# Will this change to a Trainium2 kernel pass its check?

The kernel runs 3 model parts in a row (gpt2xl, stablelm, starcoder3) on the 8 cores of one Trainium2 chip. It is written with Tile and Bass and kept as a source tree under src/, which a build step joins into one file. The check builds it, runs it in the instruction-level simulator with the race detector on, and compares the outputs with a reference. The source before the change passes.

## The change

~~~diff
--- a/src/common/arena.py
+++ b/src/common/arena.py
@@ -2,26 +2,34 @@
 from src.phases import INDEX
 LIMIT = 207 * 1024
 class Item:
-    def __init__(self, name, elements, dtype, first, last, bufs=1, traced=None):
+    def __init__(self, name, elements, dtype, first, last, bufs=1):
         self.name, self.bufs = name, bufs
-        self.traced = INDEX[traced or first]
         self.each = (elements * size_of(dtype) + 31) // 32 * 32
         self.nbytes = self.each * bufs
         self.first, self.last = INDEX[first], INDEX[last]
 def meet(a, b):
-    early, late = sorted((a, b), key=lambda i: (i.traced, i.first))
-    return early.last >= late.first
-def place(items):
-    offsets, done = {}, []
-    for it in sorted(items, key=lambda i: (-(i.last - i.first + 1) * i.nbytes, i.name)):
+    return a.first <= b.last and b.first <= a.last
+def first_fit(items):
+    offsets, done, height = {}, [], 0
+    for it in items:
         at = 0
         for other in sorted((o for o in done if meet(o, it)), key=lambda o: offsets[o.name]):
             if at + it.nbytes <= offsets[other.name]:
                 break
             at = max(at, offsets[other.name] + other.nbytes)
-        assert at + it.nbytes <= LIMIT, f"no room for {it.name}: {at} + {it.nbytes}"
         offsets[it.name] = at
+        height = max(height, at + it.nbytes)
         done.append(it)
+    return height, offsets
+def place(items):
+    tries = []
+    for weight in (0, 1, 2, 4, 8, 16, 64):
+        order = sorted(items, key=lambda i: (-(i.last - i.first + weight) * i.nbytes, i.name))
+        tries.append(first_fit(order))
+        order = sorted(items, key=lambda i: (-(i.last - i.first + 1) // (weight + 1), -i.nbytes, i.name))
+        tries.append(first_fit(order))
+    height, offsets = min(tries, key=lambda t: t[0])
+    assert height <= LIMIT, f"the plan needs {height} bytes a partition"
     return offsets
 class Arena:
     def __init__(self, tc, stack, items):
--- a/src/gpt2xl/attend.py
+++ b/src/gpt2xl/attend.py
@@ -6,11 +6,10 @@
     pieces = range(0, n, WIDE)
     high = k.arena.tile("high", [PARTS, 4, 2], F32)
     for h in range(4):
-        rows = heads.rows(h)
         for piece, a in enumerate(pieces):
             b = min(a + WIDE, n)
             ps = k.arena.acc()
-            nc.tensor.matmul(ps[:, : b - a], heads.q[h][rows, at], heads.k[h][rows, a:b], start=True, stop=b < n)
+            nc.tensor.matmul(ps[:, : b - a], heads.q[h][:, at], heads.k[h][:, a:b], start=True, stop=b < n)
             if b == n:
                 nc.tensor.matmul(ps[:, b - a - PARTS : b - a], c.ident[:], c.mask_qk[:], start=False, stop=True)
             nc.vector.tensor_reduce(high[:, h, piece : piece + 1], ps[:, : b - a], axis=ROW, op=ALU.max)
--- a/src/gpt2xl/finish.py
+++ b/src/gpt2xl/finish.py
@@ -6,12 +6,13 @@
         self.k, self.chunk, self.own = k, chunk, own
         self.total = k.arena.tile(chunk.name("total"), [PARTS, chunk.width], BF16)
         self.y = k.arena.tile(chunk.name("y0"), [PARTS, chunk.width], BF16)
-    def reduce(self, part):
+    def pull(self, part):
         turns = self.chunk.turns
         pull(self.k, [
             reduce(self.total[t::turns], part[:, t, :], "R (S p) (g c) -> S (g p) c", g=self.chunk.groups)
             for t in range(turns)
         ])
+    def add(self):
         self.k.nc.vector.tensor_add(self.y[:], self.total[:], self.own.x1[:])
     def store(self):
         k, chunk = self.k, self.chunk
--- a/src/gpt2xl/plan.py
+++ b/src/gpt2xl/plan.py
@@ -40,19 +40,18 @@
         Item("ln2_tail_temp", PARTS, F32, "proj0", "down0"),
     ]
     out += [Item(f"w_up{b}", 4 * UP, BF16, "qkv0", "up1") for b in range(3)]
-    out += [Item(f"w_down{i}", 2 * D, BF16, "qkv1", "down1", traced="qkv0") for i in range(3)]
+    out += [Item(f"w_down{i}", 2 * D, BF16, "qkv0", "down1") for i in range(3)]
     return out + [Item(f"{n}{h}", T, BF16, "ln1", "att1") for n in "qk" for h in range(4)]
-LIVES = (("qkv1", "proj0", "up0", "down0", "up1"), ("att1", "proj1", "up1", "down1", "out3"))
-def of_chunk(c, att, proj, up, down, end):
+LIVES = (("qkv1", "proj0", "att1", "up0", "down0", "up1"), ("att1", "proj1", "down0", "up1", "down1", "out3"))
+def of_chunk(c, att, proj, norm, up, down, end):
     n = c.n
-    after_norm = "up0" if c.index == 0 else "up1"
     rows = [
-        ("avg", PARTS, F32, "ln1", proj), ("x_own", c.width, BF16, "ln1", proj), ("x1", c.width, F32, proj, end),
+        ("avg", PARTS, F32, "ln1", norm), ("x_own", c.width, BF16, "ln1", proj), ("x1", c.width, F32, proj, end),
         ("hT", KT * c.tokens, BF16, "ln1", "qkv0" if c.index == 0 else "qkv1"),
         ("send_pair", CORES * n, BF16, att, proj), ("send_rest", CORES * n, BF16, att, proj),
         ("mix_pair", CORES * n, BF16, att, proj), ("mix_third", (CORES + 1) * n, BF16, att, proj),
-        ("mix_shared", n, BF16, "ln1", proj), ("h2_own", MAIN_KT * n, BF16, proj, after_norm),
-        ("h2_own_tail", 4 * n, BF16, proj, after_norm), ("h2", CORES * MAIN_KT * n, BF16, proj, up),
+        ("mix_shared", n, BF16, "ln1", proj), ("h2_own", MAIN_KT * n, BF16, norm, up),
+        ("h2_own_tail", 4 * n, BF16, norm, up), ("h2", CORES * MAIN_KT * n, BF16, norm, up),
         ("h2_tail", CORES * n, BF16, "ln1", up), ("hidden", len(UP_TILES) * c.tokens, BF16, up, down),
         ("part", c.turns * D, BF16, down, end), ("total", c.width, BF16, down, end), ("y0", c.width, BF16, down, end),
     ]
--- a/src/schedule.py
+++ b/src/schedule.py
@@ -80,9 +80,11 @@
         )
         with scope("att0"):
             first = chain(attend.all_maxima(k, FIRST, heads), attend.Mix(k, FIRST, heads, self.swap[0].sources()).run())
-            drain(weave(chain(take(values, 2), norm.flip(rows, self.hT[1], 256)), take(first, 3)))
-            drain(weave(chain(keys, values), first, (1, 2)))
+            drain(weave(norm.flip(rows, self.hT[1], 256), take(first, 3)))
+            drain(weave(keys, first, (1, 3)))
             self.swap[0].run()
+        with scope("max1"):
+            drain(weave(values, attend.all_maxima(k, SECOND, heads), (1, 3)))
     def second_chunk(self):
         k, scope, heads = self.k, self.k.nc.named_scope, self.heads
         own = self.own
@@ -92,23 +94,28 @@
             self.small.rows3.rotation()
             drain(project(k, FIRST, self.wo, self.swap[0], own[0]))
         self.w2 = load2.Weights(k)
-        k.stream.issue(*self.w2.in_loads(), *self.w2.down_loads())
-        attention = chain(attend.all_maxima(k, SECOND, heads), attend.Mix(k, SECOND, heads, self.swap[1].sources()).run())
+        k.stream.issue(*self.w2.in_loads()[:3])
+        attention = attend.Mix(k, SECOND, heads, self.swap[1].sources()).run()
         with scope("att1"):
-            drain(take(attention, 1))
+            drain(take(attention, 2))
             rows = self.norm2[0].rows(own[0].x1)
-            drain(take(attention, 2))
+            drain(take(attention, 8))
             self.norm2[0].flip(rows, self.small.groups)
             self.norm2[0].share()
             drain(attention)
-            self.swap[1].run()
+            wait = self.swap[1].run()
         self.finish = [Finish(k, c, o) for c, o in zip(CHUNKS, own)]
         self.mlp = [mlp.Mlp(k, c, self.w, n, self.small.later) for c, n in zip(CHUNKS, self.norm2)]
+        k.stream.issue(*self.w2.in_loads()[3:], *self.w2.down_loads())
         with scope("up0"):
             self.mlp[0].prepare()
             drain(self.mlp[0].up())
         with scope("proj1"):
             drain(project(k, SECOND, self.wo, self.swap[1], own[1]))
+        self.w3, self.cache = load3.Weights(k), Cache(k)
+        k.stream.issue(*self.w3.in_loads())
+        for pair in range(2):
+            self.cache.load_keys(pair)
         with scope("down0"):
             down = self.mlp[0].down()
             drain(take(down, 1))
@@ -124,28 +131,26 @@
         with scope("up1"):
             self.mlp[1].prepare()
             up = self.mlp[1].up()
-            self.finish[0].reduce(self.mlp[0].part)
+            self.finish[0].pull(self.mlp[0].part)
+            self.finish[0].add()
             drain(take(up, 3))
             rows = self.stable.rows(self.finish[0].y)
             drain(take(up, 1))
             self.stable.flip(rows, self.small)
-            wait = self.stable.share()
-            self.w3 = load3.Weights(k)
-            self.cache = Cache(k)
-            first, *rest = self.w3.in_loads()
-            k.stream.issue(first, after=wait)
-            k.stream.issue(*rest)
-            self.raw = [self.cache.load_keys(pair) for pair in range(6)]
-            k.stream.issue(self.cache.value_load(), *self.w3.o_loads())
+            self.stable.share()
+            drain(take(up, 1))
+            drain(self.cache.turn_and_load((0, 1)))
             self.finish[0].store()
             drain(up)
         with scope("gate2"):
             self.w2.pad()
-            drain(self.mlp2.gate_up())
+            k.stream.issue(self.cache.value_load())
+            drain(weave(self.mlp2.gate_up(), self.cache.turn_and_load((2, 3)), (2, 2)))
         self.finish[0].write(k.nc.scalar)
         self.finish2.residual(self.finish[0].every)
         with scope("down2"):
-            drain(self.mlp2.down())
+            k.stream.issue(*self.w3.o_loads())
+            drain(weave(self.mlp2.down(), self.cache.turn_and_load((4, 5)), (2, 1)))
     def last(self):
         k, scope = self.k, self.k.nc.named_scope
         with scope("down1"):
@@ -164,18 +169,21 @@
             own = qkv3.project(k, self.w3, self.norm3.h, self.small.rows3)
             new = qkv3.NewRows(k, own)
             drain(down)
-            self.finish[1].reduce(self.mlp[1].part)
-            self.finish[1].store()
-        with scope("cache3"):
-            for pair in range(6):
-                drain(self.cache.flip(pair, self.raw[pair]))
         with scope("turn3"):
             qkv3.turn(k, new, self.small.rows3, self.pad, self.cache.keys)
+            self.finish[1].pull(self.mlp[1].part)
         with scope("att3"):
-            own = attend3.run(k, self.pad, self.cache, new)
-        self.finish[1].write(k.nc.scalar)
+            attend = attend3.Attend(k, self.pad, self.cache, new)
+            steps = attend.run()
+            drain(take(steps, 1))
+            self.finish[1].add()
+            self.finish[1].store()
+            drain(steps)
         with scope("out3"):
-            out3.run(k, own, self.w3, self.small.rows3, x)
+            every, wait = out3.share(k, attend.own)
+            y = out3.project(k, every, self.w3, self.small.rows3, x)
+            self.finish[1].write(k.nc.sync)
+            out3.store(k, y)
 def run(k):
     p = Program(k)
     x = p.start()
--- a/src/stablelm/plan.py
+++ b/src/stablelm/plan.py
@@ -14,8 +14,8 @@
         Item("h2s_dup48", OWN, BF16, "up1", "gate2"),
         Item("h2s", CORES * MAIN_KT * OWN, BF16, "up1", "gate2"),
         Item("h2s_mixed", CORES * OWN, BF16, "up1", "gate2"),
-        Item("w_in2_dup", 3 * 2 * HID, BF16, "up0", "gate2", traced="att1"),
-        Item("w_in2_mixed", 2 * HID, BF16, "up0", "gate2", traced="att1"),
+        Item("w_in2_dup", 3 * 2 * HID, BF16, "up0", "gate2"),
+        Item("w_in2_mixed", 2 * HID, BF16, "up0", "gate2"),
         Item("tanh2", T, F32, "gate2", "gate2", bufs=2),
         Item("silu2", T, F32, "gate2", "gate2", bufs=2),
         Item("hidden2", (TILES + 1) * TURNS * PARTS, BF16, "up1", "down2"),
@@ -24,6 +24,6 @@
         Item("y1", COL, BF16, "down2", "qkv3"),
     ]
     out += [Item(f"w_in2_{b}", 4 * 2 * HID, BF16, "att1", "gate2") for b in range(3)]
-    out += [Item(f"w_down2_{i}", 3 * D, BF16, "up0", "down2", traced="att1") for i in range(2)]
+    out += [Item(f"w_down2_{i}", 3 * D, BF16, "up0", "down2") for i in range(2)]
     return out + [Item("n2_" + n, s, F32, "up1", "up1") for n, s in (("bn", 12), ("a", 2), ("b", 2), ("stats", 4), ("stats_newton", 4))]
 
--- a/src/starcoder3/attend.py
+++ b/src/starcoder3/attend.py
@@ -54,21 +54,24 @@
     out = k.arena.tile("mix3", [PARTS, PARTS], BF16)
     nc.vector.tensor_scalar_mul(out[rows, :], ps[rows, 0:PARTS], reciprocal)
     return out
-def run(k, pad, cache, new):
-    nc = k.nc
-    own = k.arena.tile("mix3_own", [PARTS, HEADS, SEQS], BF16)
-    for first in range(0, PAIRS, BATCH):
-        pairs = range(first, min(first + BATCH, PAIRS))
-        count = len(pairs) * SLOT
-        rows = slice(0, count)
-        tiles = scores(k, pairs, pad, cache.keys)
-        p, reciprocal = softmax(k, rows, tiles)
-        pt = flip(k, count, p)
-        m = mix(k, pairs, pt, cache, new, reciprocal, rows)
-        ps = k.arena.flip()
-        nc.tensor.transpose(ps[:, 0:count], m[rows, :], k.consts.ident[0:count, 0:count])
-        for j, pair in enumerate(pairs):
-            b, g = pair // KV, pair % KV
-            nc.vector.tensor_copy(own[:, g * GROUP : (g + 1) * GROUP, b], ps[:, j * SLOT : j * SLOT + GROUP])
-    return own
+class Attend:
+    def __init__(self, k, pad, cache, new):
+        self.k, self.pad, self.cache, self.new = k, pad, cache, new
+        self.own = k.arena.tile("mix3_own", [PARTS, HEADS, SEQS], BF16)
+    def run(self):
+        k, nc = self.k, self.k.nc
+        for first in range(0, PAIRS, BATCH):
+            pairs = range(first, min(first + BATCH, PAIRS))
+            count = len(pairs) * SLOT
+            rows = slice(0, count)
+            tiles = scores(k, pairs, self.pad, self.cache.keys)
+            p, reciprocal = softmax(k, rows, tiles)
+            pt = flip(k, count, p)
+            m = mix(k, pairs, pt, self.cache, self.new, reciprocal, rows)
+            ps = k.arena.flip()
+            nc.tensor.transpose(ps[:, 0:count], m[rows, :], k.consts.ident[0:count, 0:count])
+            for j, pair in enumerate(pairs):
+                b, g = pair // KV, pair % KV
+                nc.vector.tensor_copy(self.own[:, g * GROUP : (g + 1) * GROUP, b], ps[:, j * SLOT : j * SLOT + GROUP])
+            yield
 
--- a/src/starcoder3/cache.py
+++ b/src/starcoder3/cache.py
@@ -4,19 +4,18 @@
 PER_BANK = 8
 class Cache:
     def __init__(self, k):
-        self.k = k
+        self.k, self.raw = k, {}
         self.keys = k.arena.tile("k_t", [PARTS, PAIRS, PAST + 4], BF16)
         self.values = k.arena.tile("v3", [PARTS, PAIRS, TILES, PARTS], BF16)
     def _source(self, name, pair):
         return self.k.ins["starcoder3_" + name][pair // KV, pair % KV].rearrange("(p t) e -> p t e", t=TILES)
-    def load_keys(self, pair):
-        raw = self.k.arena.tile("k_raw", [PARTS, TILES, PARTS], BF16)
-        self.k.stream.issue(Load([raw], [(raw[:], self._source("k_past", pair))]))
-        return raw
+    def load_keys(self, pair, after=None):
+        self.raw[pair] = raw = self.k.arena.tile("k_raw", [PARTS, TILES, PARTS], BF16)
+        self.k.stream.issue(Load([raw], [(raw[:], self._source("k_past", pair))]), after=after)
     def value_load(self):
         return Load([self.values], [(self.values[:, pair], self._source("v_past", pair)) for pair in range(PAIRS)])
-    def flip(self, pair, raw):
-        k, nc = self.k, self.k.nc
+    def flip(self, pair):
+        k, nc, raw = self.k, self.k.nc, self.raw[pair]
         for a in range(0, TILES, PER_BANK):
             n = min(PER_BANK, TILES - a)
             ps = k.arena.flip()
@@ -25,4 +24,9 @@
             copy = nc.vector.tensor_copy if a else nc.scalar.copy
             copy(self.keys[:, pair, a * PARTS : (a + n) * PARTS], ps[:, 0 : n * PARTS])
             yield
+    def turn_and_load(self, pairs):
+        for pair in pairs:
+            yield from self.flip(pair)
+            if pair + 2 < PAIRS:
+                self.load_keys(pair + 2)
 
--- a/src/starcoder3/out.py
+++ b/src/starcoder3/out.py
@@ -11,10 +11,12 @@
     x = k.arena.tile("x3", [B, QC], BF16)
     nc.scalar.dma_start(x[:], wide[:, ds(k.rank * QC, QC)])
     return x
-def run(k, own, w, small, x):
+def share(k, own):
+    every = k.arena.tile("mix3_every", [PARTS, CORES, HEADS, SEQS], BF16)
+    wait = exchange(k, [gather(every[:].rearrange("p r h b -> p r (h b)"), own[:].rearrange("p h b -> p (h b)"), "R p f -> S p R f")])
+    return every, wait
+def project(k, every, w, small, x):
     nc = k.nc
-    every = k.arena.tile("mix3_every", [PARTS, CORES, HEADS, SEQS], BF16)
-    exchange(k, [gather(every[:].rearrange("p r h b -> p r (h b)"), own[:].rearrange("p h b -> p (h b)"), "R p f -> S p R f")])
     mix = k.arena.tile("mix3_t", [PARTS, HEADS, B], BF16)
     nc.vector.tensor_copy(mix[:].rearrange("p h (r b) -> p r h b", r=CORES), every[:])
     ps = k.arena.acc()
@@ -24,7 +26,9 @@
     nc.tensor.matmul(ps[0:B, 0:QC], small.ones[:], small.row(QC + 2 * KC, QC), start=False, stop=True)
     y = k.arena.tile("y2_own", [B, QC], BF16)
     nc.vector.tensor_tensor(y[:], ps[0:B, 0:QC], x[:], ALU.add)
+    return y
+def store(k, y):
     out = k.arena.tile("y2", [B, CORES, QC], BF16)
     exchange(k, [gather(out[:], y[:], "R p c -> S p R c")])
-    nc.sync.dma_start(k.outs[2][:, :].rearrange("s (r c) -> s r c", r=CORES), out[:])
+    k.nc.sync.dma_start(k.outs[2][:, :].rearrange("s (r c) -> s r c", r=CORES), out[:])
 
--- a/src/starcoder3/plan.py
+++ b/src/starcoder3/plan.py
@@ -9,13 +9,13 @@
         Item("cos_sin", 2, BF16, "ln1", "qkv3"),
         Item("turn_m", PARTS, BF16, "ln1", "qkv3"),
         Item("turn_s", PARTS, BF16, "ln1", "qkv3"),
-        *[Item(f"w_q3_{i}", KT // 2 * QC, BF16, "gate2", "qkv3", traced="up1") for i in range(2)],
-        Item("w_k3", KT * KC, BF16, "gate2", "qkv3", traced="up1"),
-        Item("w_v3", KT * KC, BF16, "gate2", "qkv3", traced="up1"),
-        *[Item(f"w_o3_{i}", HEADS // 2 * QC, BF16, "down2", "out3", traced="up1") for i in range(2)],
-        Item("k_raw", TILES * PARTS, BF16, "down2", "att3", bufs=PAIRS, traced="up1"),
-        Item("k_t", PAIRS * (PAST + 4), BF16, "qkv3", "att3"),
-        Item("v3", PAIRS * TILES * PARTS, BF16, "gate2", "att3", traced="up1"),
+        *[Item(f"w_q3_{i}", KT // 2 * QC, BF16, "down0", "qkv3") for i in range(2)],
+        Item("w_k3", KT * KC, BF16, "down0", "qkv3"),
+        Item("w_v3", KT * KC, BF16, "down0", "qkv3"),
+        *[Item(f"w_o3_{i}", HEADS // 2 * QC, BF16, "down2", "out3") for i in range(2)],
+        Item("k_raw", TILES * PARTS, BF16, "down0", "down2", bufs=2),
+        Item("k_t", PAIRS * (PAST + 4), BF16, "up1", "att3"),
+        Item("v3", PAIRS * TILES * PARTS, BF16, "gate2", "att3"),
         Item("n3_rows", PREV // 4, BF16, "down1", "down1"),
         Item("n3_temp", 16 * ODD, F32, "down1", "down1"),
         Item("h3_own", KT * ODD, BF16, "down1", "qkv3"),
~~~

## Review

The change rewrites placement in src/common/arena.py and moves loads and exchanges in src/schedule.py. How does the arena turn the plan into tiles, and what orders a new tile after the old one on the same bytes?

~~~text
$ cat -n src/common/arena.py | sed -n '1,80p'
1	from src.common.types import BANK, BF16, F32, PARTS, size_of
2	from src.phases import INDEX
3	LIMIT = 207 * 1024
4	class Item:
5	    def __init__(self, name, elements, dtype, first, last, bufs=1, traced=None):
6	        self.name, self.bufs = name, bufs
7	        self.traced = INDEX[traced or first]
8	        self.each = (elements * size_of(dtype) + 31) // 32 * 32
9	        self.nbytes = self.each * bufs
10	        self.first, self.last = INDEX[first], INDEX[last]
11	def meet(a, b):
12	    early, late = sorted((a, b), key=lambda i: (i.traced, i.first))
13	    return early.last >= late.first
14	def place(items):
15	    offsets, done = {}, []
16	    for it in sorted(items, key=lambda i: (-(i.last - i.first + 1) * i.nbytes, i.name)):
17	        at = 0
18	        for other in sorted((o for o in done if meet(o, it)), key=lambda o: offsets[o.name]):
19	            if at + it.nbytes <= offsets[other.name]:
20	                break
21	            at = max(at, offsets[other.name] + other.nbytes)
22	        assert at + it.nbytes <= LIMIT, f"no room for {it.name}: {at} + {it.nbytes}"
23	        offsets[it.name] = at
24	        done.append(it)
25	    return offsets
26	class Arena:
27	    def __init__(self, tc, stack, items):
28	        self.items = {i.name: i for i in items}
29	        assert len(self.items) == len(items)
30	        self.offsets = place(items)
31	        self.pool = stack.enter_context(tc.sbuf_pool(name="arena", bufs=1))
32	        self.psum = stack.enter_context(tc.psum_pool(name="psum", bufs=2))
33	    def tile(self, name, shape, dtype):
34	        item, elements = self.items[name], 1
35	        for d in shape[1:]:
36	            elements *= d
37	        used = (elements * size_of(dtype) + 31) // 32 * 32
38	        assert used == item.each or (used < item.each and item.bufs == 1), (name, shape)
39	        return self.pool.tile(list(shape), dtype, name=name, tag=name, bufs=item.bufs, offset=self.offsets[name])
40	    def acc(self):
41	        return self.psum.tile([PARTS, BANK // 4], F32, name="acc", tag="acc", bufs=6)
42	    def flip(self, dtype=BF16):
43	        return self.psum.tile([PARTS, BANK // size_of(dtype)], dtype, name="flip" + str(size_of(dtype)), tag="flip", bufs=2)
~~~

Nothing printed yet answers the order question. What is the program order in src/schedule.py before the change?

~~~text
$ cat -n src/schedule.py | sed -n '1,80p'
1	from src.common.types import BF16, PARTS
2	from src.common.weave import chain, run as drain, take, weave
3	from src.gpt2xl import attend, load, mlp, qkv
4	from src.gpt2xl.config import CHUNKS, KT, LAST
5	from src.gpt2xl.finish import Finish
6	from src.gpt2xl.ln1 import Norm, load_x
7	from src.gpt2xl.project import Norm2, project
8	from src.gpt2xl.swap import Swap
9	from src.small import SmallInputs
10	from src.stablelm import load as load2
11	from src.stablelm.finish import Finish as Finish2
12	from src.stablelm.mlp import Mlp as Mlp2
13	from src.stablelm.norm import Norm as NormStable
14	from src.starcoder3 import attend as attend3
15	from src.starcoder3 import load as load3
16	from src.starcoder3 import out as out3
17	from src.starcoder3 import qkv as qkv3
18	from src.starcoder3.cache import Cache
19	from src.starcoder3.norm import Norm as Norm3
20	FIRST, SECOND = CHUNKS
21	class Program:
22	    def __init__(self, k):
23	        self.k = k
24	    def start(self):
25	        k, g = self.k, self.k.nc.gpsimd
26	        small = self.small = SmallInputs(k)
27	        k.stream.issue(*small.first_loads(), queue=k.nc.scalar)
28	        self.att = load.Attention(k)
29	        x = [load_x(k, t) for t in range(2)]
30	        k.stream.issue(self.att.load("q"), self.att.load("k"))
31	        self.hT = [k.arena.tile(c.name("hT"), [PARTS, KT, c.tokens], BF16) for c in CHUNKS]
32	        for t in self.hT:
33	            g.memset(t[LAST:PARTS, KT - 1, :], 0.0)
34	        self.wo = load.Out(k)
35	        self.wo.pad()
36	        self.heads = qkv.Heads(k)
37	        k.consts.masks()
38	        self.swap = [Swap(k, c) for c in CHUNKS]
39	        for s in self.swap:
40	            s.prepare()
41	        self.own = [load.OwnRows(k, c) for c in CHUNKS]
42	        return x
43	    def prepare(self):
44	        k = self.k
45	        self.norm2 = [Norm2(k, c) for c in CHUNKS]
46	        self.stable = NormStable(k)
47	        self.norm3 = Norm3(k)
48	        for n in (*self.norm2, self.stable, self.norm3):
49	            n.prepare()
50	        self.w = load.Mlp(k)
51	        self.w.pad()
52	        self.finish2 = Finish2(k)
53	        self.finish2.prepare()
54	        self.pad = qkv3.query_pad(k)
55	    def first_norm(self, x):
56	        k, scope, heads, att = self.k, self.k.nc.named_scope, self.heads, self.att
57	        with scope("ln1"):
58	            norm = Norm(k, self.small.first)
59	            rows = norm.pair([t[:] for t in x])
60	            x = [load_x(k, t) for t in (2, 3)]
61	            k.stream.issue(att.load("v"))
62	            self.small.first.flip()
63	            drain(norm.flip(rows, self.hT[0], 0))
64	            rows = norm.pair([t[:] for t in x])
65	            x = [load_x(k, t) for t in (4, 5)]
66	            k.stream.issue(*self.wo.loads())
67	            k.stream.issue(*(o.load() for o in self.own), *self.small.later_loads())
68	        with scope("qkv0"):
69	            drain(qkv.project_qk(k, FIRST, att.q, self.hT[0], heads, heads.q, self.small.first, "b_q"))
70	            drain(qkv.project_qk(k, FIRST, att.key, self.hT[0], heads, heads.k, self.small.first, "b_k"))
71	            drain(norm.flip(rows, self.hT[1], 0))
72	            drain(qkv.project_v(k, FIRST, att.v, self.hT[0], heads, self.small.value_bias))
73	            rows = norm.pair([t[:] for t in x])
74	        self.prepare()
75	        k.stream.issue(*self.w.up_loads(), *self.w.down_loads())
76	        values = qkv.project_v(k, SECOND, att.v, self.hT[1], heads, self.small.value_bias)
77	        keys = chain(
78	            qkv.project_qk(k, SECOND, att.q, self.hT[1], heads, heads.q, self.small.first, "b_q"),
79	            qkv.project_qk(k, SECOND, att.key, self.hT[1], heads, heads.k, self.small.first, "b_k"),
80	        )
~~~

What is the rest of the program order in src/schedule.py before the change, from the second chunk to the end?

~~~text
$ cat -n src/schedule.py | sed -n '80,159p'
80	        )
81	        with scope("att0"):
82	            first = chain(attend.all_maxima(k, FIRST, heads), attend.Mix(k, FIRST, heads, self.swap[0].sources()).run())
83	            drain(weave(chain(take(values, 2), norm.flip(rows, self.hT[1], 256)), take(first, 3)))
84	            drain(weave(chain(keys, values), first, (1, 2)))
85	            self.swap[0].run()
86	    def second_chunk(self):
87	        k, scope, heads = self.k, self.k.nc.named_scope, self.heads
88	        own = self.own
89	        with scope("proj0"):
90	            self.small.flip()
91	            self.w.scale_bias()
92	            self.small.rows3.rotation()
93	            drain(project(k, FIRST, self.wo, self.swap[0], own[0]))
94	        self.w2 = load2.Weights(k)
95	        k.stream.issue(*self.w2.in_loads(), *self.w2.down_loads())
96	        attention = chain(attend.all_maxima(k, SECOND, heads), attend.Mix(k, SECOND, heads, self.swap[1].sources()).run())
97	        with scope("att1"):
98	            drain(take(attention, 1))
99	            rows = self.norm2[0].rows(own[0].x1)
100	            drain(take(attention, 2))
101	            self.norm2[0].flip(rows, self.small.groups)
102	            self.norm2[0].share()
103	            drain(attention)
104	            self.swap[1].run()
105	        self.finish = [Finish(k, c, o) for c, o in zip(CHUNKS, own)]
106	        self.mlp = [mlp.Mlp(k, c, self.w, n, self.small.later) for c, n in zip(CHUNKS, self.norm2)]
107	        with scope("up0"):
108	            self.mlp[0].prepare()
109	            drain(self.mlp[0].up())
110	        with scope("proj1"):
111	            drain(project(k, SECOND, self.wo, self.swap[1], own[1]))
112	        with scope("down0"):
113	            down = self.mlp[0].down()
114	            drain(take(down, 1))
115	            rows = self.norm2[1].rows(own[1].x1)
116	            drain(take(down, 2))
117	            self.norm2[1].flip(rows, self.small.groups)
118	            self.norm2[1].share()
119	            drain(down)
120	    def middle(self):
121	        k, scope = self.k, self.k.nc.named_scope
122	        self.mlp2 = Mlp2(k, self.w2, self.stable)
123	        self.mlp2.prepare()
124	        with scope("up1"):
125	            self.mlp[1].prepare()
126	            up = self.mlp[1].up()
127	            self.finish[0].reduce(self.mlp[0].part)
128	            drain(take(up, 3))
129	            rows = self.stable.rows(self.finish[0].y)
130	            drain(take(up, 1))
131	            self.stable.flip(rows, self.small)
132	            wait = self.stable.share()
133	            self.w3 = load3.Weights(k)
134	            self.cache = Cache(k)
135	            first, *rest = self.w3.in_loads()
136	            k.stream.issue(first, after=wait)
137	            k.stream.issue(*rest)
138	            self.raw = [self.cache.load_keys(pair) for pair in range(6)]
139	            k.stream.issue(self.cache.value_load(), *self.w3.o_loads())
140	            self.finish[0].store()
141	            drain(up)
142	        with scope("gate2"):
143	            self.w2.pad()
144	            drain(self.mlp2.gate_up())
145	        self.finish[0].write(k.nc.scalar)
146	        self.finish2.residual(self.finish[0].every)
147	        with scope("down2"):
148	            drain(self.mlp2.down())
149	    def last(self):
150	        k, scope = self.k, self.k.nc.named_scope
151	        with scope("down1"):
152	            down = self.mlp[1].down()
153	            self.finish2.reduce(self.mlp2.part)
154	            drain(take(down, 6))
155	            rows = self.norm3.rows(self.finish2.y)
156	            drain(take(down, 2))
157	            self.norm3.flip(rows, self.small)
158	            self.norm3.share()
159	            self.finish2.store()
~~~

The arena lines give every tag of the sbuf pool one fixed offset; the order between tags on shared bytes was not shown. The schedule lines show program order. Hazards to follow: overlapping lives, operands that now span all partitions in the scores, slot order of k_raw. Which rows of the query and key heads are written?

~~~text
$ cat -n src/gpt2xl/qkv.py | sed -n '1,80p'
1	from src.common.types import ACT, ALU, BF16, PARTS
2	from src.gpt2xl.config import HD, KT, T
3	class Heads:
4	    def __init__(self, k):
5	        nc, tile = k.nc, k.arena.tile
6	        self.q = [tile(f"q{h}", [PARTS, T], BF16) for h in range(4)]
7	        self.k = [tile(f"k{h}", [PARTS, T], BF16) for h in range(4)]
8	        self.v = tile("v_ones", [PARTS, T // PARTS, 4, PARTS], BF16)
9	        nc.gpsimd.memset(self.v[:, :, :, HD:PARTS], 1.0)
10	        for h in range(4):
11	            other = self.max_rows(h, HD)
12	            nc.gpsimd.memset(self.q[h][other, :], 0.0)
13	            nc.gpsimd.memset(self.k[h][other, :], 0.0)
14	            nc.gpsimd.tensor_copy(self.k[h][self.max_rows(h, 32), :], k.consts.ident[0:32, h : h + 1].to_broadcast([32, T]))
15	    def rows(self, h):
16	        return slice(HD, PARTS) if h % 2 else slice(0, HD)
17	    def max_rows(self, h, count):
18	        first = 0 if h % 2 else HD
19	        return slice(first, first + count)
20	def project_qk(k, chunk, w, hT, heads, dst, vec, bias):
21	    nc, n = k.nc, chunk.tokens
22	    for pair in range(2):
23	        ps = k.arena.acc()
24	        for kt in range(KT):
25	            nc.tensor.matmul(ps[:, :n], w[:, kt, pair * PARTS : (pair + 1) * PARTS], hT[:, kt, :], start=kt == 0, stop=kt == KT - 1)
26	        for half in range(2):
27	            h = 2 * pair + half
28	            rows = heads.rows(h)
29	            out = dst[h][rows, chunk.start : chunk.end]
30	            b = vec.col(bias + str(pair), 0, rows)
31	            if half:
32	                nc.scalar.activation(out, ps[rows, :n], ACT.Identity, bias=b)
33	            else:
34	                nc.vector.tensor_scalar(out, ps[rows, :n], b, None, op0=ALU.add)
35	        yield
36	def project_v(k, chunk, w, hT, heads, bias):
37	    nc = k.nc
38	    for t in chunk.tiles:
39	        at = t * PARTS - chunk.start
40	        ps = k.arena.acc()
41	        for kt in range(KT):
42	            nc.tensor.matmul(ps[:, : 4 * HD], hT[:, kt, at : at + PARTS], w[:, kt, :], start=kt == 0, stop=kt == KT - 1)
43	        nc.vector.tensor_tensor(heads.v[:, t, :, 0:HD], ps[:, : 4 * HD].rearrange("p (h e) -> p h e", e=HD), bias[:], ALU.add)
44	        yield
~~~

How do the maxima and the Mix generator use the heads, given that the change splits them across scopes?

~~~text
$ cat -n src/gpt2xl/attend.py | sed -n '1,80p'
1	from src.common.types import ACT, ALU, BF16, CORES, F32, PARTS, ROW, WIDE
2	from src.gpt2xl.config import HD, SCALE
3	def maxima(k, i, heads):
4	    nc, c = k.nc, k.consts
5	    n, at = (i + 1) * PARTS, slice(i * PARTS, (i + 1) * PARTS)
6	    pieces = range(0, n, WIDE)
7	    high = k.arena.tile("high", [PARTS, 4, 2], F32)
8	    for h in range(4):
9	        rows = heads.rows(h)
10	        for piece, a in enumerate(pieces):
11	            b = min(a + WIDE, n)
12	            ps = k.arena.acc()
13	            nc.tensor.matmul(ps[:, : b - a], heads.q[h][rows, at], heads.k[h][rows, a:b], start=True, stop=b < n)
14	            if b == n:
15	                nc.tensor.matmul(ps[:, b - a - PARTS : b - a], c.ident[:], c.mask_qk[:], start=False, stop=True)
16	            nc.vector.tensor_reduce(high[:, h, piece : piece + 1], ps[:, : b - a], axis=ROW, op=ALU.max)
17	        if h % 2:
18	            yield
19	    low = k.arena.tile("low", [PARTS, 32], BF16)
20	    nc.vector.memset(low[:, 4:32], 0.0)
21	    nc.vector.tensor_reduce(low[:, 0:4], high[:, :, 0 : len(pieces)], axis=ROW, op=ALU.max, negate=True)
22	    yield
23	    ps = k.arena.flip()
24	    nc.tensor.transpose(ps[0:32, 0:PARTS], low[:], c.ident[:])
25	    for h in range(4):
26	        out = heads.q[h][heads.max_rows(h, 32), at]
27	        if h % 2:
28	            nc.vector.tensor_copy(out, ps[0:32, 0:PARTS])
29	        else:
30	            nc.scalar.copy(out, ps[0:32, 0:PARTS])
31	def all_maxima(k, chunk, heads):
32	    for i in chunk.tiles:
33	        yield from maxima(k, i, heads)
34	class Mix:
35	    def __init__(self, k, chunk, heads, send):
36	        self.k, self.chunk, self.heads, self.send = k, chunk, heads, send
37	        self.last = chunk.tiles[-1]
38	    def scores(self, h, j):
39	        k, nc, c, chunk, heads = self.k, self.k.nc, self.k.consts, self.chunk, self.heads
40	        q0 = max(chunk.start, j * PARTS)
41	        n = chunk.end - q0
42	        diagonal = j * PARTS >= chunk.start
43	        ps = k.arena.acc()
44	        nc.tensor.matmul(ps[:, :n], heads.k[h][:, j * PARTS : (j + 1) * PARTS], heads.q[h][:, q0 : chunk.end], start=True, stop=not diagonal)
45	        if diagonal:
46	            nc.tensor.matmul(ps[:, :PARTS], c.ident[:], c.mask_kq[:], start=False, stop=True)
47	        p = k.arena.tile("prob", [PARTS, WIDE], BF16)
48	        nc.scalar.activation(p[:, :n], ps[:, :n], ACT.Exp, scale=SCALE)
49	        return p, q0 - chunk.start, n
50	    def values(self, h, j, p, at, n, out):
51	        self.k.nc.tensor.matmul(out[:, at : self.chunk.tokens], self.heads.v[:, j, h, :], p[:, :n], start=j == 0, stop=j == self.last)
52	    def finish(self, h, ps):
53	        k, nc, chunk = self.k, self.k.nc, self.chunk
54	        rec = k.arena.tile("rec", [HD, WIDE], F32)
55	        nc.vector.reciprocal(rec[:, : chunk.tokens], ps[HD:PARTS, : chunk.tokens])
56	        at = 0
57	        for row, _, count in chunk.ranges:
58	            cols = slice(at, at + CORES * count)
59	            by_owner = lambda ap: ap.rearrange("p (s j) -> p s j", s=CORES)
60	            nc.vector.tensor_tensor(self.send[h][:, :, row : row + count], by_owner(ps[0:HD, cols]), by_owner(rec[:, cols]), ALU.mult)
61	            at += CORES * count
62	    def run(self):
63	        steps = [(h, j) for h in range(4) for j in range(self.last + 1)]
64	        out, ahead = None, [self.scores(*steps[0])]
65	        for i, (h, j) in enumerate(steps):
66	            if i + 1 < len(steps):
67	                ahead.append(self.scores(*steps[i + 1]))
68	            yield
69	            if j == 0:
70	                out = self.k.arena.acc()
71	            self.values(h, j, *ahead.pop(0), out)
72	            if j == self.last:
73	                self.finish(h, out)
~~~

The q and k spare rows are memset to zero and one row of k is one, so full-partition scores add zero until the maxima are written. Which phases does the change's plan index?

~~~text
$ cat -n src/phases.py | sed -n '1,40p'
1	ORDER = (
2	    "ln1", "qkv0", "qkv1", "proj0", "att1", "up0", "proj1", "down0", "up1", "gate2", "down2", "down1", "qkv3", "att3",
3	    "out3", "end",
4	)
5	INDEX = {name: i for i, name in enumerate(ORDER)}
~~~

k_t and v3 are taken in the Cache constructor, earlier than their planned first phase. What does docs say of fixed offsets and overlapping tags?

~~~text
$ grep -rnE 'offset=|overlap|same bytes|release|collective\(' docs
(library or docs, not printed)
~~~

The docs grep pointed to the Tile offsets part of docs/trainium-docs/programming-models/02-tile.md, lines 48 to 54. Is the order between overlapping tags set by the first write or by the tile call?

~~~text
$ cat -n docs/trainium-docs/programming-models/02-tile.md | sed -n '46,84p'
(library or docs, not printed)
~~~

The Tile page says a first write waits for the last use of tiles written earlier on its bytes, so the first writes, not the constructors, decide that order. Whether the plan fits 207 KiB is open. Which constants size the items?

~~~text
$ grep -rnE '^ *[A-Z][A-Z0-9_, ]* = |class Chunk|self\.(n|width|turns|groups|tokens|pieces|ranges)|def name|return .*name' src
src/starcoder3/config.py:2:B, D, PREV = 24, 3072, 2048
src/starcoder3/config.py:3:PAST = 1408
src/starcoder3/config.py:4:HD, KV, GROUP = 128, 2, 12
src/starcoder3/config.py:5:HEADS = KV * GROUP
src/starcoder3/config.py:6:EPS = 1e-05
src/starcoder3/config.py:7:SCALE = 0.088388348
src/starcoder3/config.py:8:KT = D // PARTS
src/starcoder3/config.py:9:OWN = 24
src/starcoder3/config.py:10:ODD = OWN // 2
src/starcoder3/config.py:11:SEQS = B // CORES
src/starcoder3/config.py:12:PAIRS = SEQS * KV
src/starcoder3/config.py:13:QC = D // CORES
src/starcoder3/config.py:14:KC = KV * HD // CORES
src/starcoder3/config.py:15:TILES = PAST // PARTS
src/starcoder3/config.py:16:SLOT = 32
src/starcoder3/config.py:17:COL = PREV // 4
src/starcoder3/config.py:18:BLOCKS = COL // PARTS
src/starcoder3/config.py:21:SHARDS = {
src/starcoder3/cache.py:4:PER_BANK = 8
src/starcoder3/cache.py:11:        return self.k.ins["starcoder3_" + name][pair // KV, pair % KV].rearrange("(p t) e -> p t e", t=TILES)
src/starcoder3/attend.py:3:KEYS = PAST + 1
src/starcoder3/attend.py:4:BATCH = 4
src/starcoder3/attend.py:5:PIECES = [(a, min(a + WIDE, KEYS)) for a in range(0, KEYS, WIDE)]
src/starcoder3/qkv.py:4:WIDTH = QC + 2 * KC
src/schedule.py:20:FIRST, SECOND = CHUNKS
src/schedule.py:45:        self.norm2 = [Norm2(k, c) for c in CHUNKS]
src/schedule.py:47:        self.norm3 = Norm3(k)
src/schedule.py:48:        for n in (*self.norm2, self.stable, self.norm3):
src/schedule.py:99:            rows = self.norm2[0].rows(own[0].x1)
src/schedule.py:101:            self.norm2[0].flip(rows, self.small.groups)
src/schedule.py:102:            self.norm2[0].share()
src/schedule.py:106:        self.mlp = [mlp.Mlp(k, c, self.w, n, self.small.later) for c, n in zip(CHUNKS, self.norm2)]
src/schedule.py:115:            rows = self.norm2[1].rows(own[1].x1)
src/schedule.py:117:            self.norm2[1].flip(rows, self.small.groups)
src/schedule.py:118:            self.norm2[1].share()
src/schedule.py:155:            rows = self.norm3.rows(self.finish2.y)
src/schedule.py:157:            self.norm3.flip(rows, self.small)
src/schedule.py:158:            self.norm3.share()
src/schedule.py:164:            own = qkv3.project(k, self.w3, self.norm3.h, self.small.rows3)
src/common/arena.py:3:LIMIT = 207 * 1024
(144 lines in all)
~~~

What sizes and lives do the stablelm items have?

~~~text
$ grep -rnE 'Item\(|^[A-Z][A-Z0-9_, ]* = |memset|yield|arena\.(acc|flip)|for n, s' src/stablelm
src/stablelm/norm.py:29:        ps = k.arena.flip()
src/stablelm/config.py:2:T, D, FF = 192, 2048, 5632
src/stablelm/config.py:3:PREV = 1600
src/stablelm/config.py:4:REPEAT = D - PREV
src/stablelm/config.py:5:EPS = 1e-06
src/stablelm/config.py:6:OWN = T // CORES
src/stablelm/config.py:7:SLOT = 32
src/stablelm/config.py:8:HID = FF // CORES
src/stablelm/config.py:9:TILES = HID // PARTS
src/stablelm/config.py:10:HALF = HID - TILES * PARTS
src/stablelm/config.py:11:TURNS = 2
src/stablelm/config.py:12:TURN = OWN // TURNS
src/stablelm/config.py:13:COL = D // 4
src/stablelm/config.py:14:BLOCKS, PREV_COL, TAIL = 3, 400, 16
src/stablelm/config.py:15:MAIN_KT = 15
src/stablelm/config.py:16:SPLIT = REPEAT - PREV_COL
src/stablelm/config.py:17:SHARDS = {
src/stablelm/mlp.py:9:        self.k.nc.gpsimd.memset(self.hidden[:], 0.0)
src/stablelm/mlp.py:23:            ps = k.arena.acc()
src/stablelm/mlp.py:30:            yield
src/stablelm/mlp.py:31:        ps = k.arena.acc()
src/stablelm/mlp.py:37:        yield
src/stablelm/mlp.py:42:                ps = k.arena.acc()
src/stablelm/mlp.py:47:                yield
src/stablelm/plan.py:6:        Item("avg2_a", PARTS, F32, "ln1", "up1"),
src/stablelm/plan.py:7:        Item("avg2_b", PARTS, F32, "ln1", "up1"),
src/stablelm/plan.py:8:        Item("x2", COL, BF16, "ln1", "down1"),
src/stablelm/plan.py:9:        Item("n2_rows", PREV_COL, BF16, "up1", "up1"),
src/stablelm/plan.py:10:        Item("n2_temp", 12 * OWN, F32, "up1", "up1"),
src/stablelm/plan.py:11:        Item("h2s_own", MAIN_KT * OWN, BF16, "up1", "gate2"),
src/stablelm/plan.py:12:        Item("h2s_tail", 4 * OWN, BF16, "up1", "gate2"),
src/stablelm/plan.py:13:        Item("h2s_dup16", OWN, BF16, "up1", "gate2"),
src/stablelm/plan.py:14:        Item("h2s_dup48", OWN, BF16, "up1", "gate2"),
src/stablelm/plan.py:15:        Item("h2s", CORES * MAIN_KT * OWN, BF16, "up1", "gate2"),
src/stablelm/plan.py:16:        Item("h2s_mixed", CORES * OWN, BF16, "up1", "gate2"),
src/stablelm/plan.py:17:        Item("w_in2_dup", 3 * 2 * HID, BF16, "up0", "gate2", traced="att1"),
src/stablelm/plan.py:18:        Item("w_in2_mixed", 2 * HID, BF16, "up0", "gate2", traced="att1"),
src/stablelm/plan.py:19:        Item("tanh2", T, F32, "gate2", "gate2", bufs=2),
src/stablelm/plan.py:20:        Item("silu2", T, F32, "gate2", "gate2", bufs=2),
src/stablelm/plan.py:21:        Item("hidden2", (TILES + 1) * TURNS * PARTS, BF16, "up1", "down2"),
(48 lines in all)
~~~

What are the constants and the chunk geometry of gpt2xl, which size items of its plan?

~~~text
$ cat -n src/gpt2xl/config.py | sed -n '1,60p'
1	from src.common.types import ALL, CORES, PARTS
2	T, D, FF = 768, 1600, 6400
3	HEADS, HD = 25, 64
4	EPS = 1e-05
5	SCALE = 0.125
6	KT = 13
7	LAST = D - (KT - 1) * PARTS
8	OWN_HEADS = 3
9	OWN_COLS = OWN_HEADS * HD
10	SHARED = CORES * OWN_COLS
11	UP = FF // CORES
12	UP_TILES = [PARTS] * (UP // PARTS) + [UP % PARTS]
13	COL = 400
14	BLOCKS = 3
15	TAIL = COL - BLOCKS * PARTS
16	MAIN_KT = 4 * BLOCKS
17	SHARDS = {
18	    "gpt2xl_w_up": (None, ALL),
19	    "gpt2xl_b_up": (ALL,),
20	    "gpt2xl_w_down": (ALL, None),
21	}
22	class Chunk:
23	    def __init__(self, index, start, end, ranges):
24	        self.index, self.start, self.end, self.ranges = index, start, end, ranges
25	        self.tokens = end - start
26	        self.n = self.tokens // CORES
27	        self.tiles = range(start // PARTS, end // PARTS)
28	        self.groups = PARTS // self.n
29	        self.width = D // self.groups
30	        self.pieces = self.width // COL
31	        self.turns = self.n * CORES // PARTS
32	    def name(self, text):
33	        return f"{text}{self.index}"
34	CHUNKS = (
35	    Chunk(0, 0, 256, ((0, 0, 24), (24, 192, 8))),
36	    Chunk(1, 256, 768, ((0, 256, 64),)),
37	)
~~~

Many large items live through up1 under the new plan, but not all of its items are printed yet, so its sum against 211,968 bytes is still open. Which other items live through up1, and how large are they?

~~~text
$ grep -rnE 'Item\(.*"(ln1|qkv0|qkv1|proj0|att1|up0|down0|up1)", "(up1|gate2|down2|down1|qkv3|att3|out3|end)"|Item\(f?"(vec|g_|same|row|y|part)' src
src/starcoder3/plan.py:6:        Item("avg3", PARTS, F32, "ln1", "down1"),
src/starcoder3/plan.py:7:        Item("bias_rows", 2 * QC + 2 * KC, BF16, "ln1", "out3"),
src/starcoder3/plan.py:8:        Item("ones_row", B, BF16, "ln1", "out3"),
src/starcoder3/plan.py:9:        Item("cos_sin", 2, BF16, "ln1", "qkv3"),
src/starcoder3/plan.py:10:        Item("turn_m", PARTS, BF16, "ln1", "qkv3"),
src/starcoder3/plan.py:11:        Item("turn_s", PARTS, BF16, "ln1", "qkv3"),
src/starcoder3/plan.py:29:        Item("q_pad", PAIRS * SLOT, BF16, "ln1", "att3"),
src/starcoder3/plan.py:40:        Item("y2_own", QC, BF16, "out3", "end"),
src/starcoder3/plan.py:41:        Item("y2", CORES * QC, BF16, "out3", "end"),
src/small.py:11:        Item("vec_groups_rows", g.COL, BF16, "ln1", "att1"), Item("vec_groups", 64, F32, "ln1", "up1"),
src/small.py:12:        Item("vec_later_rows", PARTS, BF16, "ln1", "att1"), Item("vec_later", 33, F32, "ln1", "down1"),
src/small.py:13:        Item("vec_groups3_rows", c.COL, BF16, "ln1", "att1"), Item("vec_groups3", 32, F32, "ln1", "down1"),
src/gpt2xl/plan.py:6:        Item("ident", PARTS, BF16, "ln1", "end"),
src/gpt2xl/plan.py:10:        Item("vec_first_rows", PARTS, BF16, "ln1", "ln1"),
src/gpt2xl/plan.py:11:        Item("vec_first", 30, F32, "ln1", "qkv1"),
src/gpt2xl/plan.py:12:        Item("same32", PARTS, F32, "ln1", "qkv1"),
src/gpt2xl/plan.py:13:        Item("same64", PARTS, F32, "ln1", "qkv1"),
src/gpt2xl/plan.py:27:        Item("w_up_tail", UP, BF16, "qkv0", "up1"),
src/gpt2xl/plan.py:28:        Item("w_down_last", D, BF16, "qkv0", "down1"),
src/gpt2xl/plan.py:42:    out += [Item(f"w_up{b}", 4 * UP, BF16, "qkv0", "up1") for b in range(3)]
src/gpt2xl/plan.py:43:    out += [Item(f"w_down{i}", 2 * D, BF16, "qkv1", "down1", traced="qkv0") for i in range(3)]
src/stablelm/plan.py:6:        Item("avg2_a", PARTS, F32, "ln1", "up1"),
src/stablelm/plan.py:7:        Item("avg2_b", PARTS, F32, "ln1", "up1"),
src/stablelm/plan.py:8:        Item("x2", COL, BF16, "ln1", "down1"),
src/stablelm/plan.py:9:        Item("n2_rows", PREV_COL, BF16, "up1", "up1"),
src/stablelm/plan.py:10:        Item("n2_temp", 12 * OWN, F32, "up1", "up1"),
src/stablelm/plan.py:11:        Item("h2s_own", MAIN_KT * OWN, BF16, "up1", "gate2"),
src/stablelm/plan.py:12:        Item("h2s_tail", 4 * OWN, BF16, "up1", "gate2"),
src/stablelm/plan.py:13:        Item("h2s_dup16", OWN, BF16, "up1", "gate2"),
src/stablelm/plan.py:14:        Item("h2s_dup48", OWN, BF16, "up1", "gate2"),
src/stablelm/plan.py:15:        Item("h2s", CORES * MAIN_KT * OWN, BF16, "up1", "gate2"),
src/stablelm/plan.py:16:        Item("h2s_mixed", CORES * OWN, BF16, "up1", "gate2"),
src/stablelm/plan.py:17:        Item("w_in2_dup", 3 * 2 * HID, BF16, "up0", "gate2", traced="att1"),
src/stablelm/plan.py:18:        Item("w_in2_mixed", 2 * HID, BF16, "up0", "gate2", traced="att1"),
src/stablelm/plan.py:21:        Item("hidden2", (TILES + 1) * TURNS * PARTS, BF16, "up1", "down2"),
src/stablelm/plan.py:22:        Item("part2", TURNS * D, BF16, "down2", "down1"),
src/stablelm/plan.py:24:        Item("y1", COL, BF16, "down2", "qkv3"),
src/stablelm/plan.py:26:    out += [Item(f"w_in2_{b}", 4 * 2 * HID, BF16, "att1", "gate2") for b in range(3)]
src/stablelm/plan.py:27:    out += [Item(f"w_down2_{i}", 3 * D, BF16, "up0", "down2", traced="att1") for i in range(2)]
src/stablelm/plan.py:28:    return out + [Item("n2_" + n, s, F32, "up1", "up1") for n, s in (("bn", 12), ("a", 2), ("b", 2), ("stats", 4), ("stats_newton", 4))]
~~~

The last result gave further items that live through up1, among them w_up_tail, w_down_last, ident, avg3, bias_rows, q_pad and 544 bytes of vec items. With them the printed sizes for up1 sum to about 210,688 of 211,968 bytes. Whether one of the fourteen first-fit orders packs this tightly was not worked out; the question for the run is whether placement succeeds and the new order holds.

## Verdict

1. The change replaces traced lives by plain intervals, moves the loads of w_q3, w_k3, w_v3 and the first key pairs earlier and those of v3 and w_o3 later, splits pulls, and moves the chunk 1 maxima before proj0, into a new scope max1 with the chunk 1 values.
2. The Tile page (lines 46 to 66) orders tiles on shared bytes by first write, so the constructor in Cache does not count. The first writes match the plan: w_q3, w_k3, w_v3 and k_raw in down0, k_t in up1, v3 in gate2, w_o3 in down2; w_down2_{i} in up0. The Norm2 tiles h2_own, h2_own_tail and h2 start in att1 and down0, as the new norm entry says.
3. k_raw has two slots; cache.py flips pair p before it loads p+2, so no slot waits on a later read.
4. Full-partition maxima: qkv.py lines 10 to 14 zero the spare q rows, and attend.py writes them after that tile's scores, so the added products are zero.
5. finish.py add reads total and x1, and both live to out3 for chunk 1, so the late pull, add and store fit.
6. The heaviest risk is memory. Up1 sums to 210,688 bytes, 1,280 below LIMIT. Whether first fit packs it stays open; fourteen orders are tried, so it likely fits.
7. Engine orders in the collective code were not read in the library and also stay open. Weighed together, the kernel likely passes.

Forecast: passes.

## The check

~~~text
tile_stack_gpt2xl_stablelm_starcoder3.py: 39 modules, 1688 lines
Relative error of output 0 in the simulator: 4.058e-03
Relative error of output 1 in the simulator: 5.713e-03
Relative error of output 2 in the simulator: 6.237e-03
1 passed
~~~

## What the pass rests on

The run passed with relative errors of 4.058e-03, 5.713e-03 and 6.237e-03, so placement found room. The next run asks whether the planned first phase of k_t in src/starcoder3/plan.py carries the early key flips in up1, when it is set back to qkv3 and other items may take those bytes.

The plan reserves k_t from up1, because cache.flip now writes it there and attend3 reads it in att3. Tile orders tiles on shared bytes by first write. If the plan reserves k_t only from qkv3, items such as part2, tanh2, silu2 or n3_temp may lie on its bytes although they are first written after k_t. Each then waits for the last use of k_t in att3, while att3 itself needs the results of down2 and down1. The scheduler should find that cycle at the build.

~~~diff
--- a/src/starcoder3/plan.py
+++ b/src/starcoder3/plan.py
@@ -14,7 +14,7 @@
         Item("w_v3", KT * KC, BF16, "down0", "qkv3"),
         *[Item(f"w_o3_{i}", HEADS // 2 * QC, BF16, "down2", "out3") for i in range(2)],
         Item("k_raw", TILES * PARTS, BF16, "down0", "down2", bufs=2),
-        Item("k_t", PAIRS * (PAST + 4), BF16, "up1", "att3"),
+        Item("k_t", PAIRS * (PAST + 4), BF16, "qkv3", "att3"),
         Item("v3", PAIRS * TILES * PARTS, BF16, "gate2", "att3"),
         Item("n3_rows", PREV // 4, BF16, "down1", "down1"),
         Item("n3_temp", 16 * ODD, F32, "down1", "down1"),
~~~

Likely a deadlock from Tile's scheduler at the build: a tile first written in gate2, down2 or down1 likely waits for k_t, whose last read in att3 depends on that tile. No core should run.

~~~text
tile_stack_gpt2xl_stablelm_starcoder3.py: 39 modules, 1688 lines
E   concourse.bass_interp.DeadlockException: Deadlock detected!
E   Tile k_t_1638 (needed by I-1939, InstTensorCopy from src/starcoder3/cache.py:25) is waiting for a slot of tag 'k_t' (without tag= or offset=, a tile's tag is its name) of pool 'arena' (bufs=1); live tiles on the bytes of that tag's free slots: avg3_649, vec_groups3_1142, vec_later_1140, w_down0_656, w_down1_657, w_down2_658, x2_662.
E   Tile flip2_1950 (needed by I-1951, InstMatmult from src/starcoder3/cache.py:23) is waiting for a slot of tag 'flip' of pool 'psum' (bufs=2); all of that tag's slots are held by flip2_1930, flip2_1940.
E   Tile k_raw_1965 (needed by I-3175, InstRemoteWaitInc from src/common/stream.py:16) is waiting for a slot of tag 'k_raw' (without tag= or offset=, a tile's tag is its name) of pool 'arena' (bufs=2); all of that tag's slots are held by k_raw_1661, k_raw_1945.
E   If the tiles on a line above must be live at the same time, raise bufs= for their tag or give some of them another tag.
E   If tiles on the same bytes must be live at the same time, give one of them other bytes, for example with offset= or a larger ring window.
Core 0 deadlocked waiting for tile slot k_t_1638 (space=SB, bytes=2170880, tag=Some("k_t_arena_102")) in I-1939
Core 0 deadlocked waiting for tile slot flip2_1950 (space=PSUM, bytes=262144, tag=Some("flip_psum_105")) in I-1951
Core 0 deadlocked waiting for tile slot k_t_1638 (space=SB, bytes=2170880, tag=Some("k_t_arena_102")) in I-1944
Core 0 deadlocked waiting for tile slot k_raw_1965 (space=SB, bytes=360448, tag=Some("k_raw_arena_102")) in I-3175
(cores stuck: [0]; every core's waits and its program are in check.log)
1 failed
~~~

## Why

The changed schedule.py flips key pairs 0 and 1 in up1, and starcoder3/plan.py reserves k_t from up1; that kernel passed. With only that entry set back to qkv3, the build ended in a scheduler deadlock: k_t, needed by the copy at cache.py:25, waited for bytes held by avg3, vec_groups3, vec_later, w_down0 to w_down2 and x2, all planned until down1, which schedule.py runs after up1. The change's other parts are not isolated.

The deadlock was forecast, but with the wrong direction: k_t itself waited. Both flip slots were held too; which link kept the holders from finishing is not isolated.

In this kernel, no flip into k_t came before its reserved phase in the source before the change or in the version that passed; the build with flips in up1 and k_t reserved from qkv3 deadlocked.

Read before the verdict: src/common/arena.py:1-80, src/schedule.py:1-80, src/schedule.py:80-159, src/gpt2xl/qkv.py:1-80, src/gpt2xl/attend.py:1-80, src/phases.py:1-40, docs/trainium-docs/programming-models/02-tile.md:46-84, src/gpt2xl/config.py:1-60.
